# Will this change to a Trainium2 kernel pass its check?

The kernel runs 3 model parts in a row (ditl, santa, persimmon) on the 8 cores of one Trainium2 chip. It is written with Tile and Bass and kept as a source tree under src/, which a build step joins into one file. The check builds it, runs it in the instruction-level simulator with the race detector on, and compares the outputs with a reference. The source before the change passes.

## The change

~~~diff
--- /dev/null
+++ b/src/common/bias.py
@@ -0,0 +1,7 @@
+def load(eng, rows, vectors):
+    for i, vector in enumerate(vectors):
+        eng.dma_start(out=rows[32 * i : 32 * i + 1, :], in_=vector.unsqueeze(0))
+def start(nc, bank, ones, rows, i, cols, stop=False):
+    p = slice(32 * i, 32 * i + 1)
+    return nc.tensor.matmul(bank, ones[p, 0 : bank.shape[0]], rows[p, cols], start=True, stop=stop)
+
--- a/src/ditl/ffn.py
+++ b/src/ditl/ffn.py
@@ -1,3 +1,4 @@
+from src.common import bias
 from src.common.section import section
 from src.common.types import ACT
 from src.ditl import out
@@ -22,19 +23,20 @@
         s.free(s.pe, m.h2, *a.banks(4, 5, 6, 7))
         s.free(s.act, m.hid, m.bmod, *a.banks(4, 5, 6, 7))
 def down(env, m):
-    nc, a = env.nc, env.arena
-    out.base(env, m, m.x1, m.gate1, m.bd)
+    nc, a, c = env.nc, env.arena, env.consts
     fold.weights(env, env.santa)
     with section(env, "a_down", 1) as s:
+        for nb in range(2):
+            bias.start(nc, a.bank(nb), c.ones, m.brow, 2, slice(nb * 512, (nb + 1) * 512))
         for k in range(32):
             w = env.stream.get(f"a_down{k // 4}")
             for nb in range(2):
-                last = nc.tensor.matmul(a.bank(nb), m.hid[:, k, :], w[:, k % 4, nb * 512 : (nb + 1) * 512], start=k == 0, stop=k == 31)
+                last = nc.tensor.matmul(a.bank(nb), m.hid[:, k, :], w[:, k % 4, nb * 512 : (nb + 1) * 512], start=False, stop=k == 31)
             if k % 4 == 3:
                 s.pe.up(last)
                 s.free(s.pe, w)
         for nb in range(2):
-            out.residual(env, m, s, m.y, nb, a.bank(nb), m.gate1)
-        s.free(s.pe, m.hid, *a.banks(0, 1))
-        s.free(s.dve, m.tmp, m.xg, m.gate1, m.y, *a.banks(0, 1))
+            out.residual(env, m, s, m.y, m.x1, nb, a.bank(nb), m.gate1)
+        s.free(s.pe, m.hid, m.brow, c.ones, *a.banks(0, 1))
+        s.free(s.dve, m.tmp, m.x1, m.gate1, m.y, *a.banks(0, 1))
 
--- a/src/ditl/layer.py
+++ b/src/ditl/layer.py
@@ -51,7 +51,6 @@
         weights.out(env)
         weights.up(env, range(0, 8))
         mod.load_gates(env, m)
-        out.load(env, m)
         warm.up(env, 8, 7)
         attention.run(env, m)
         for g, mix in enumerate((m.mix0, m.mix1)):
@@ -61,7 +60,6 @@
         warm.up(env, 2, 7)
 def feed_forward_half(env, load_next):
     m = env.ditl
-    out.base(env, m, m.x, m.gate0, m.bo)
     out.run(env, m)
     mod.gate(env, m, 1, 0)
     env.stream.hold()
--- a/src/ditl/out.py
+++ b/src/ditl/out.py
@@ -1,20 +1,13 @@
-from src.common import norm
+from src.common import bias, norm
 from src.common.section import section
 from src.common.types import ADD, MUL
-from src.common.weights import broadcast
 from src.ditl import ln
-def load(env, m):
-    for name, dst in (("ditl_b_o", m.bo), ("ditl_b_down", m.bd)):
-        env.nc.sync.dma_start(out=dst[:], in_=broadcast(env.ins[name], 1024))
-def base(env, m, x, gate, bias):
-    env.nc.gpsimd.tensor_tensor(out=m.tmp[:], in0=gate[:], in1=bias[:], op=MUL)
-    env.nc.gpsimd.tensor_tensor(out=m.xg[:], in0=m.tmp[:], in1=x[:], op=ADD)
-def residual(env, m, s, out, nb, bank, gate):
+def residual(env, m, s, out, x, nb, bank, gate):
     nc, cols = env.nc, slice(nb * 512, nb * 512 + 512)
     nc.vector.wait_ge(s.pe.sem, s.pe.n)
     n = s.dve.up(nc.vector.tensor_tensor(out=m.tmp[:, cols], in0=bank, in1=gate[:, cols], op=MUL))
     nc.vector.wait_ge(s.dve.sem, n)
-    n = s.dve.up(nc.vector.tensor_tensor(out=out[:, cols], in0=m.tmp[:, cols], in1=m.xg[:, cols], op=ADD))
+    n = s.dve.up(nc.vector.tensor_tensor(out=out[:, cols], in0=m.tmp[:, cols], in1=x[:, cols], op=ADD))
     nc.vector.wait_ge(s.dve.sem, n)
     return n
 def run(env, m):
@@ -22,17 +15,19 @@
     ws = [env.stream.get(f"a_o{j}") for j in range(2)]
     with section(env, "a_out", 1) as s:
         for nb in range(2):
+            cols = slice(nb * 512, (nb + 1) * 512)
+            bias.start(nc, a.bank(nb), c.ones, m.brow, 1, cols)
             for r in range(8):
-                last = nc.tensor.matmul(a.bank(nb), m.mixes[:, r].rearrange("p g i -> p (g i)"), ws[r // 4][:, r % 4, nb * 512 : (nb + 1) * 512], start=r == 0, stop=r == 7)
+                last = nc.tensor.matmul(a.bank(nb), m.mixes[:, r].rearrange("p g i -> p (g i)"), ws[r // 4][:, r % 4, cols], start=False, stop=r == 7)
             s.pe.up(last)
             if nb == 0:
                 env.stream.go(nc.tensor)
-            residual(env, m, s, m.x1, nb, a.bank(nb), m.gate0)
-            norm.stats(nc, s, m.x1[:, nb * 512 : (nb + 1) * 512], m.work, nb)
-        s.free(s.pe, *ws, m.mixes)
+            residual(env, m, s, m.x1, m.x, nb, a.bank(nb), m.gate0)
+            norm.stats(nc, s, m.x1[:, cols], m.work, nb)
+        s.free(s.pe, *ws, m.mixes, m.brow, c.ones)
         ln.second(env, m, s)
         s.free(s.pe, m.xn, c.ident, *a.banks(0, 2))
-        s.free(s.dve, m.tmp, m.x1, m.xn, m.xg, m.gate0, m.work, m.cols, m.h2, *a.banks(0, 2))
+        s.free(s.dve, m.tmp, m.x, m.x1, m.xn, m.gate0, m.work, m.cols, m.h2, *a.banks(0, 2))
         s.free(s.act, m.h2, m.cols, *a.banks(2, 3))
         s.free(s.pool, m.work, c.minus_half)
 
--- a/src/ditl/plan.py
+++ b/src/ditl/plan.py
@@ -21,7 +21,7 @@
     "qo": ([128, 8, 128], BF16, A + 30 * KB),
     "ko": ([128, 8, 128], BF16, A + 32 * KB),
     "vo": ([128, 8, 128], BF16, A + 34 * KB),
-    "bv": ([128, 1024], BF16, A + 36 * KB),
+    "brow": ([128, 1024], BF16, A + 76 * KB),
     "q": ([128, 2, 2, 8, 64], BF16, A + 44 * KB),
     "k": ([128, 2, 8, 128], BF16, A + 48 * KB),
     "v": ([128, 8, 2, 65], BF16, A + 52 * KB),
@@ -32,11 +32,8 @@
     "mix1": ([128, 512], BF16, A + 59 * KB),
     "mixes": ([128, 8, 2, 64], BF16, A + 60 * KB),
     "h2": ([128, 8, 128], BF16, A + 62 * KB),
-    "bo": ([128, 1024], BF16, A + 64 * KB),
-    "bd": ([128, 1024], BF16, A + 66 * KB),
     "gate0": ([128, 1024], F32, A + 68 * KB),
     "gate1": ([128, 1024], F32, A + 72 * KB),
-    "xg": ([128, 1024], F32, A + 76 * KB),
     "tmp": ([128, 1024], F32, A + 80 * KB),
     "z0": ([8, 2048], BF16, A + 84 * KB),
     "z1": ([8, 4096], BF16, A + 88 * KB),
--- a/src/ditl/qkv.py
+++ b/src/ditl/qkv.py
@@ -1,8 +1,8 @@
+from src.common import bias
 from src.common.section import section
 from src.common.types import ACT, ADD
-from src.common.weights import broadcast
 def load(env, m):
-    env.nc.scalar.dma_start(out=m.bv[:], in_=broadcast(env.ins["ditl_b_v"], 1024))
+    bias.load(env.nc.scalar, m.brow, [env.ins[name][:] for name in ("ditl_b_v", "ditl_b_o", "ditl_b_down")])
 def prepare(env, m):
     nc = env.nc
     for h, lo in ((0, 64), (1, 0)):
@@ -21,27 +21,30 @@
                     w = ws[k // 4][:, k % 4, (4 * half + i) * 128 : (4 * half + i + 1) * 128]
                     last = nc.tensor.matmul(ps[:, i * 128 : (i + 1) * 128], w, m.h[:, k, :], start=k == 0, stop=k == 7)
             n, pairs = s.pe.up(last), slice(4 * half, 4 * half + 4)
-            bias = m.bmod[:, first + 4 * half : first + 4 * half + 4]
+            col = m.bmod[:, first + 4 * half : first + 4 * half + 4]
             if half == 0:
                 nc.vector.wait_ge(s.pe.sem, n)
-                s.dve.up(nc.vector.tensor_tensor(out=out[:, pairs, :], in0=ps.rearrange("p (s t) -> p s t", s=4), in1=bias.unsqueeze(2).broadcast_to([128, 4, 128]), op=ADD))
+                s.dve.up(nc.vector.tensor_tensor(out=out[:, pairs, :], in0=ps.rearrange("p (s t) -> p s t", s=4), in1=col.unsqueeze(2).broadcast_to([128, 4, 128]), op=ADD))
             else:
                 nc.scalar.wait_ge(s.pe.sem, n)
                 for i in range(4):
-                    s.act.up(nc.scalar.activation(out[:, 4 + i, :], ps[:, i * 128 : (i + 1) * 128], ACT.Identity, bias=bias[:, i : i + 1]))
+                    s.act.up(nc.scalar.activation(out[:, 4 + i, :], ps[:, i * 128 : (i + 1) * 128], ACT.Identity, bias=col[:, i : i + 1]))
         s.free(s.pe, m.h, *ws, *a.banks(*banks))
         s.free(s.dve, out, m.bmod, *a.banks(banks[0]))
         s.free(s.act, out, m.bmod, *a.banks(banks[1]))
 def values(env, m):
-    nc, a = env.nc, env.arena
+    nc, a, c = env.nc, env.arena, env.consts
     ws = [env.stream.get(f"a_v{j}") for j in range(2)]
     with section(env, "a_v") as s:
         for half in range(2):
             ps, cols = a.bank(6 + half), slice(512 * half, 512 * half + 512)
+            bias.start(nc, ps, c.ones, m.brow, 0, cols)
             for k in range(8):
-                last = nc.tensor.matmul(ps, m.h[:, k, :], ws[k // 4][:, k % 4, cols], start=k == 0, stop=k == 7)
-            nc.vector.wait_ge(s.pe.sem, s.pe.up(last))
-            s.dve.up(nc.vector.tensor_tensor(out=m.vo[:, 4 * half : 4 * half + 4, :].rearrange("p s f -> p (s f)"), in0=ps, in1=m.bv[:, cols], op=ADD))
-        s.free(s.pe, m.h, *ws, *a.banks(6, 7))
-        s.free(s.dve, m.vo, m.bv, *a.banks(6, 7))
+                last = nc.tensor.matmul(ps, m.h[:, k, :], ws[k // 4][:, k % 4, cols], start=False, stop=k == 7)
+            eng, up, copy = ((nc.vector, s.dve, nc.vector.tensor_copy), (nc.scalar, s.act, nc.scalar.copy))[half]
+            eng.wait_ge(s.pe.sem, s.pe.up(last))
+            up.up(copy(m.vo[:, 4 * half : 4 * half + 4, :].rearrange("p s f -> p (s f)"), ps))
+        s.free(s.pe, m.h, m.brow, c.ones, *ws, *a.banks(6, 7))
+        s.free(s.dve, m.vo, *a.banks(6))
+        s.free(s.act, m.vo, *a.banks(7))
 
--- a/src/persimmon/ln.py
+++ b/src/persimmon/ln.py
@@ -6,8 +6,6 @@
 def run(env, m, x):
     nc, c, a = env.nc, env.consts, env.arena
     with section(env, "c_ln") as s:
-        for i in range(4):
-            s.dve.up(nc.vector.bn_stats(out=m.work[ROWS, 6 * i : 6 * i + 6], in_=x[ROWS, i * 512 : (i + 1) * 512]))
         n = norm.normalise(nc, s, m.xn[ROWS], x[ROWS], m.work, 4, cfg.EPS, c.minus_half, ROWS)[-1]
         nc.tensor.wait_ge(s.dve.sem, n)
         ps = a.bank(0).bitcast(BF16)[:, 0 : 16 * 48]
--- a/src/santa/ffn.py
+++ b/src/santa/ffn.py
@@ -31,21 +31,23 @@
                 for k in range(cfg.HID):
                     last = nc.tensor.matmul(bank, hid[:, k, t * 128 : (t + 1) * 128], ws[k // 2][:, k % 2, nb * 512 : (nb + 1) * 512], start=k == 0, stop=k == cfg.HID - 1)
                 return last
-            groups.run(matmuls, (nc.vector, s.dve, lambda bank: [nc.vector.tensor_copy(part[:, t, :], bank)]))
+            groups.run(matmuls, (nc.scalar, s.act, lambda bank: [nc.scalar.copy(part[:, t, :], bank)]))
             s.free(s.pe, a.psum[groups.banks[t % 2]])
-            s.free(s.dve, a.psum[groups.banks[t % 2]])
+            s.free(s.act, a.psum[groups.banks[t % 2]])
         s.free(s.pe, hid, *ws)
-        s.free(s.dve, part)
-def base(env, m):
-    env.nc.gpsimd.tensor_tensor(out=m.x1[:], in0=m.x1[:], in1=m.bd[:], op=ADD)
-def add_up(env, m, g, nb, which):
+        s.free(s.act, part)
+def add_up(env, m, g, nb, which, stats=None):
     nc, a, fold, rows = env.nc, env.arena, env.consts.fold, slice(64 * g, 64 * g + 48)
     z, ps, cols = getattr(m, f"z{nb}"), env.arena.bank(4 + nb % 2), slice(nb * 512, (nb + 1) * 512)
     with section(env, f"b_sum{g}{nb}", which) as s:
         for t in range(3):
             last = nc.tensor.matmul(ps[rows], fold[:, t, :], z[:, t, :], start=t == 0, stop=t == 2)
         nc.vector.wait_ge(s.pe.sem, s.pe.up(last))
-        s.dve.up(nc.vector.tensor_tensor(out=m.y[rows, cols], in0=ps[rows], in1=m.x1[rows, cols], op=ADD))
+        n = s.dve.up(nc.vector.tensor_tensor(out=m.y[rows, cols], in0=ps[rows], in1=m.x1[rows, cols], op=ADD))
+        if stats is not None:
+            nc.vector.wait_ge(s.dve.sem, n)
+            s.dve.up(nc.vector.bn_stats(out=stats[rows, 6 * nb : 6 * nb + 6], in_=m.y[rows, cols]))
+            s.free(s.dve, stats)
         s.free(s.pe, z, fold, *a.banks(4 + nb % 2))
         s.free(s.dve, m.y, m.x1, *a.banks(4 + nb % 2))
 
--- a/src/santa/layer.py
+++ b/src/santa/layer.py
@@ -35,17 +35,18 @@
         warm.up(env, 12, 3)
         qkv.queries(env, m)
         qkv.order(env, m)
-        out.prepare(env, m, x)
         attention.run(env, m)
         for g, mix in ((1, m.mix1), (0, m.mix0)):
             exchange.scatter(cc, 3, m.mixes[:, :, :, 64 * g : 64 * g + 48], mix[:], "R p h (S i) -> S p R h i", wait=g == 0, acquire=m.mixes[:])
     warm.up(env, 8, 3)
     at = {name: env.pack_b.at[name][0] for name in env.pack_b.at}
-    with tc.collective(replica_groups=ALL, shared_outs=[m.h2s0[:], m.h2s1[:]], sems=2) as cc:
-        out.run(env, m, (at["g_m"], at["b_m"]))
+    with tc.collective(replica_groups=ALL, shared_outs=[env.y0_all[:, :, :], m.h2s0[:], m.h2s1[:]], sems=3) as cc:
+        ditl.finish(env, cc, 2)
+        out.run(env, m, x, (at["g_m"], at["b_m"]))
         exchange.gather(cc, 0, m.h2s1[:], m.h2[:, 1], "R p k i -> S p R k i")
         exchange.gather(cc, 1, m.h2s0[:], m.h2[:, 0], "R p k i -> S p R k i")
     env.b_up = at["b_up"]
+    out.add_bias(env, m)
     for j in range(3):
         persimmon.turn_keys(env, j)
     warm.up(env, 6, 7)
@@ -54,7 +55,7 @@
     exchange.scatter(cc, slot, getattr(m, f"z{nb}")[:], (m.part0, m.part1)[nb % 2][:], "R (S i) t f -> S (R i) t f", i=16)
 def add_up(env, cc, slot, g, nb, which):
     m, cols = env.santa, slice(nb * 512, (nb + 1) * 512)
-    ffn.add_up(env, m, g, nb, which)
+    ffn.add_up(env, m, g, nb, which, env.persimmon.work if g else None)
     exchange.gather(cc, slot, env.y1[g][nb], m.y[64 * g : 64 * g + 48, cols], "R p f -> S R p f")
 def store(env, g, nb):
     cols = slice(nb * 512, (nb + 1) * 512)
@@ -63,54 +64,53 @@
     tc, m = env.tc, env.santa
     env.stream.hold()
     weights.down(env)
-    ffn.base(env, m)
-    with tc.collective(replica_groups=ALL, shared_outs=[m.z0[:], m.z1[:], m.z2[:], m.z3[:], env.y0_all[:, :, :], env.y1[1][0:3]], sems=8) as cc:
+    with tc.collective(replica_groups=ALL, shared_outs=[m.z0[:], m.z1[:], m.z2[:], m.z3[:], env.y1[1][0:2]], sems=6) as cc:
         for part in range(4):
             ffn.up(env, m, 1, part, env.b_up)
-            if part == 0:
-                ditl.finish(env, cc, 7)
-            elif part == 2:
+            if part == 1:
                 ditl.store(env)
-            elif part == 3:
                 persimmon.load_late(env)
         for nb in range(4):
             ffn.down(env, m, 1, nb)
             send(env, cc, nb, nb)
-            if nb:
-                add_up(env, cc, 3 + nb, 1, nb - 1, (nb + 1) % 2)
             if nb > 1:
-                store(env, 1, nb - 2)
+                add_up(env, cc, 2 + nb, 1, nb - 2, nb % 2)
 def block_0(env):
     tc, m, c = env.tc, env.santa, env.persimmon
-    with tc.collective(replica_groups=ALL, shared_outs=[c.hs[:], env.y1[1][3], m.z0[:]], sems=3) as cc:
+    with tc.collective(replica_groups=ALL, shared_outs=[c.hs[:], env.y1[1][2:4], m.z0[:], m.z1[:]], sems=5) as cc:
         ffn.up(env, m, 0, 0, env.b_up)
-        add_up(env, cc, 1, 1, 3, 1)
+        add_up(env, cc, 1, 1, 2, 1)
+        add_up(env, cc, 2, 1, 3, 0)
+        ffn.up(env, m, 0, 1, env.b_up)
         persimmon.norm(env)
-        ffn.up(env, m, 0, 1, env.b_up)
         persimmon.share(env, cc, 0)
+        store(env, 1, 0)
+        store(env, 1, 1)
+        ffn.up(env, m, 0, 2, env.b_up)
+        ffn.up(env, m, 0, 3, env.b_up)
         store(env, 1, 2)
-        ffn.up(env, m, 0, 2, env.b_up)
         store(env, 1, 3)
         persimmon.project(env)
-        ffn.up(env, m, 0, 3, env.b_up)
+        ffn.down(env, m, 0, 0)
+        send(env, cc, 3, 0)
         persimmon.score(env)
-        ffn.down(env, m, 0, 0)
-        send(env, cc, 2, 0)
-    with tc.collective(replica_groups=ALL, shared_outs=[c.mixes[:], c.ys[:], m.z1[:], m.z2[:], m.z3[:], env.y1[0][:, :, :, :]], sems=9) as cc:
+        ffn.down(env, m, 0, 1)
+        send(env, cc, 4, 1)
+    with tc.collective(replica_groups=ALL, shared_outs=[c.mixes[:], c.ys[:], m.z2[:], m.z3[:], env.y1[0][:, :, :, :]], sems=8) as cc:
         persimmon.weigh(env)
         persimmon.mix(env, cc, 0)
-        ffn.down(env, m, 0, 1)
-        send(env, cc, 2, 1)
-        add_up(env, cc, 5, 0, 0, 0)
+        ffn.down(env, m, 0, 2)
+        send(env, cc, 2, 2)
+        add_up(env, cc, 4, 0, 0, 0)
         persimmon.output(env, cc, 1)
-        for nb in (2, 3):
-            ffn.down(env, m, 0, nb)
-            send(env, cc, nb + 1, nb)
-            add_up(env, cc, nb + 4, 0, nb - 1, (nb + 1) % 2)
-            if nb == 2:
-                persimmon.finish(env)
-            store(env, 0, nb - 2)
-        add_up(env, cc, 8, 0, 3, 0)
+        ffn.down(env, m, 0, 3)
+        send(env, cc, 3, 3)
+        add_up(env, cc, 5, 0, 1, 1)
+        store(env, 0, 0)
+        persimmon.finish(env)
+        add_up(env, cc, 6, 0, 2, 0)
+        store(env, 0, 1)
+        add_up(env, cc, 7, 0, 3, 1)
         store(env, 0, 2)
         store(env, 0, 3)
 
--- a/src/santa/out.py
+++ b/src/santa/out.py
@@ -1,35 +1,40 @@
-from src.common import norm
+from src.common import bias, norm
 from src.common.section import section
 from src.common.types import ADD
-from src.common.weights import broadcast
 from src.santa import ln
 def load(env, m):
-    for name, dst in (("santa_b_o", m.bo), ("santa_b_down", m.bd)):
-        env.nc.sync.dma_start(out=dst[:], in_=broadcast(env.ins[name], 2048))
-def prepare(env, m, x):
-    nc = env.nc
-    for b in range(2):
-        cols = slice(b * 1024, (b + 1) * 1024)
-        nc.gpsimd.tensor_tensor(out=m.x1[:, cols], in0=m.bo[:, cols], in1=x[:], op=ADD)
-def run(env, m, cols):
+    halves = [env.ins[name][h : h + 1024] for name in ("santa_b_o", "santa_b_down") for h in (0, 1024)]
+    bias.load(env.nc.sync, m.brow, halves)
+def run(env, m, x, cols):
     nc, a, c = env.nc, env.arena, env.consts
     ws = [env.stream.get(f"b_o{j}") for j in range(8)]
     with section(env, "b_out", 1) as s:
         for nb in range(4):
-            bank, part = a.bank(4 + nb), slice(nb * 512, (nb + 1) * 512)
+            bank, part, half = a.bank(4 + nb), slice(nb * 512, (nb + 1) * 512), slice(nb % 2 * 512, (nb % 2 + 1) * 512)
+            bias.start(nc, bank, c.ones, m.brow, nb // 2, half)
             for k in range(16):
-                last = nc.tensor.matmul(bank, m.mixes[:, k // 2, k % 2, :], ws[k // 2][:, k % 2, part], start=k == 0, stop=k == 15)
+                last = nc.tensor.matmul(bank, m.mixes[:, k // 2, k % 2, :], ws[k // 2][:, k % 2, part], start=False, stop=k == 15)
                 if nb + k == 0:
                     env.stream.go(nc.tensor)
             nc.vector.wait_ge(s.pe.sem, s.pe.up(last))
-            n = s.dve.up(nc.vector.tensor_tensor(out=m.x1[:, part], in0=bank, in1=m.x1[:, part], op=ADD))
+            n = s.dve.up(nc.vector.tensor_tensor(out=m.x1[:, part], in0=bank, in1=x[:, half], op=ADD))
             nc.vector.wait_ge(s.dve.sem, n)
             norm.stats(nc, s, m.x1[:, part], m.work, nb)
-        s.free(s.pe, *ws, m.mixes, *a.banks(4, 5, 6, 7))
-        s.free(s.dve, *a.banks(4, 5, 6, 7))
+        s.free(s.pe, *ws, m.mixes, m.brow, c.ones, *a.banks(4, 5, 6, 7))
+        s.free(s.dve, x, *a.banks(4, 5, 6, 7))
         ln.second(env, m, s, cols)
         s.free(s.pe, m.xn2, c.ident, *a.banks(0, 2))
         s.free(s.dve, m.x1, m.xn2, m.work, m.cols, m.h2, *a.banks(0, 2))
         s.free(s.act, m.h2, m.cols, *a.banks(0, 2))
         s.free(s.pool, m.work, c.minus_half)
+def add_bias(env, m):
+    nc, a, c = env.nc, env.arena, env.consts
+    with section(env, "b_bd", 0) as s:
+        for nb in range(4):
+            part = slice(nb * 512, (nb + 1) * 512)
+            last = bias.start(nc, a.bank(4 + nb), c.ones, m.brow, 2 + nb // 2, slice(nb % 2 * 512, (nb % 2 + 1) * 512), stop=True)
+            nc.vector.wait_ge(s.pe.sem, s.pe.up(last))
+            s.dve.up(nc.vector.tensor_tensor(out=m.x1[:, part], in0=a.bank(4 + nb), in1=m.x1[:, part], op=ADD))
+        s.free(s.pe, m.brow, c.ones, *a.banks(4, 5, 6, 7))
+        s.free(s.dve, m.x1, *a.banks(4, 5, 6, 7))
 
--- a/src/santa/plan.py
+++ b/src/santa/plan.py
@@ -10,8 +10,7 @@
     "cols": ([128, 44], F32, T + 6688),
     "bias": ([128, 4], F32, T + 6880),
     "work": ([128, 64], F32, A + 8 * KB),
-    "bo": ([128, 2048], BF16, A + 67 * KB),
-    "bd": ([128, 2048], BF16, A + 71 * KB),
+    "brow": ([128, 1024], BF16, A + 67 * KB),
     "xn": ([128, 1024], BF16, A + 6 * KB),
     "xt": ([128, 2, 8, 48], BF16, A + 40 * KB),
     "xs0": ([128, 8, 8, 48], BF16, A + 12 * KB),
--- a/src/santa/qkv.py
+++ b/src/santa/qkv.py
@@ -24,13 +24,14 @@
         for g, xs in ((1, m.xs1), (0, m.xs0)):
             for h in range(2):
                 def matmuls(bank):
+                    if g + h == 0:
+                        env.stream.go(nc.tensor)
                     for k in range(8):
                         last = nc.tensor.matmul(bank[:, 0:384], m.wf[:, k, h * 128 : (h + 1) * 128], xs[:, :, k, :], start=k == 0, stop=k == 7)
                     return last
                 out, bias = m.q[:, h, g * 384 : (g + 1) * 384], m.bias[:, h : h + 1]
                 groups.run(matmuls, (nc.scalar, s.act, lambda bank: [nc.scalar.activation(out, bank[:, 0:384], ACT.Identity, bias=bias)]))
             s.free(s.pe, xs)
-        env.stream.go(nc.tensor)
         s.free(s.pe, m.wf, *a.banks(4, 5, 6, 7))
         s.free(s.act, m.q, m.bias, *a.banks(4, 5, 6, 7))
 def order(env, m):
~~~

## Review

The change replaces broadcast bias tiles by one-partition rows and matmuls against a ones tile, so the first matter is what that tile is. Which lines of src/ define or use ones, and what shape and partitions does the tile have?

~~~text
$ grep -rnE 'ones|brow|minus_half' src
src/ditl/mod.py:35:            last = nc.tensor.matmul(ps[:, i : i + 1], z[:, i * 128 : (i + 1) * 128], c.ones[0:8, 0:1], start=True, stop=True)
src/ditl/mod.py:41:        s.free(s.pe, z, c.ones, *env.arena.banks(0))
src/ditl/mod.py:49:            nc.tensor.matmul(bank, c.ones[0:8, :], m.z1[:, cols], start=True, stop=False)
src/ditl/mod.py:50:            n = s.pe.up(nc.tensor.matmul(bank, c.ones[0:1, :], m.bgate[:, g, half * 512 : (half + 1) * 512], start=False, stop=True))
src/ditl/mod.py:53:        s.free(s.pe, m.z1, m.bgate, c.ones, *a.banks(4, 5))
src/ditl/ln.py:7:    ready = norm.normalise(nc, s, m.xn[:], x[:], m.work, 2, cfg.EPS, c.minus_half)
src/ditl/ln.py:24:        s.free(s.dve, m.x, m.xn, m.work, c.minus_half)
src/ditl/ln.py:26:        s.free(s.pool, m.work, c.minus_half)
src/ditl/out.py:37:        s.free(s.pool, m.work, c.minus_half)
src/common/norm.py:4:def normalise(nc, s, out, x, work, groups, eps, minus_half, rows=slice(0, 128)):
src/common/norm.py:12:    n = s.pool.up(nc.gpsimd.tensor_tensor(out=r, in0=w[:, at + 2 : at + 3], in1=minus_half[rows], op=POW))
src/common/warm.py:6:            last = nc.tensor.matmul(ps, c.ones[:], c.blocks[:].rearrange("p b f -> p (b f)"), start=True, stop=True)
src/common/warm.py:8:        s.free(s.pe, c.ones, c.blocks, *env.arena.banks(bank))
src/common/consts.py:5:    "ones": ([P, P], BF16, 256),
src/common/consts.py:10:    "ones32": ([P, P], F32, 2560),
src/common/consts.py:11:    "minus_half": ([P, 1], F32, 3072),
src/common/consts.py:25:    nc.gpsimd.memset(c.ones[:], 1.0)
src/common/consts.py:26:    nc.gpsimd.memset(c.ones32[:], 1.0)
src/common/consts.py:27:    nc.gpsimd.memset(c.minus_half[:], -0.5)
src/common/consts.py:28:    pick(out=c.ident[:], in_=c.ones[:], pattern=[[-1, P]], compare_op=mybir.AluOpType.is_equal, fill=0.0, base=0, channel_multiplier=1)
src/common/consts.py:29:    pick(out=c.ident32[:], in_=c.ones32[:], pattern=[[-1, P]], compare_op=mybir.AluOpType.is_equal, fill=0.0, base=0, channel_multiplier=1)
src/common/consts.py:32:            pick(out=c.blocks[lo : lo + 64, b, :], in_=c.ones[lo : lo + 64, :], pattern=[[0, P]],
src/santa/ln.py:12:        ready = norm.normalise(nc, s, m.xn[:], x[:], m.work, 2, cfg.EPS, c.minus_half)[-1]
src/santa/ln.py:19:        s.free(s.dve, x, m.xn, m.work, m.xt, c.minus_half, *a.banks(0))
src/santa/ln.py:22:        s.free(s.pool, m.work, c.minus_half)
src/santa/ln.py:25:    ready = norm.normalise(nc, s, m.xn2[:], m.x1[:], m.work, 4, cfg.EPS, c.minus_half)
src/santa/attention.py:29:            last = nc.tensor.matmul(bank[:, lo:384], c.ones[:], m.mb[:, index, lo:384], start=False, stop=True)
src/santa/attention.py:61:        s.free(s.pe, m.q, m.kt, m.v, m.pt, m.mw, m.mb, m.mixq, c.ident, c.ones, c.causal, c.causal_t, *everything)
src/santa/out.py:34:        s.free(s.pool, m.work, c.minus_half)
src/persimmon/values.py:13:            last = nc.tensor.matmul(sums[:, 0:192].rearrange("p (g n) -> p g n", n=8), c.ones[:], m.px[:, :, i, :], start=i == 0, stop=i == 8)
src/persimmon/values.py:14:        last = nc.tensor.matmul(sums[:, 192:384].rearrange("p (g n) -> p g n", n=8), c.ones[:], m.px[:, :, 8, :], start=False, stop=True, skip_group_check=True)
src/persimmon/values.py:46:        s.free(s.pe, m.v, m.px, m.u, c.ident, c.ones, c.stack, *a.banks(0, 2))
src/persimmon/ln.py:11:        n = norm.normalise(nc, s, m.xn[ROWS], x[ROWS], m.work, 4, cfg.EPS, c.minus_half, ROWS)[-1]
src/persimmon/ln.py:24:        s.free(s.pool, m.work, c.minus_half)
src/persimmon/rotate.py:16:        s.pool.up(nc.gpsimd.tensor_tensor(out=r, in0=ss, in1=c.minus_half[0:48].broadcast_to([48, 8]), op=POW))
src/persimmon/rotate.py:50:        s.free(s.pool, m.ss, c.minus_half)
~~~

The tile ones is 128 by 128 in BF16 (src/common/consts.py line 5), so rows at partitions 0, 32, 64 and 96 exist. What lies in ditl's arena at A + 64 KB to A + 80 KB, and how is a tile of the plan placed?

~~~text
$ cat -n src/ditl/plan.py | sed -n '1,70p'
1	from src.common.types import BF16, F32, KB
2	A = 4 * KB
3	TABLE = {
4	    "x": ([128, 1024], BF16, A),
5	    "x1": ([128, 1024], F32, A + 2 * KB),
6	    "xn": ([128, 1024], BF16, A + 6 * KB),
7	    "work": ([128, 64], F32, A + 8 * KB),
8	    "own": ([128, 32], F32, A + 8 * KB + 256),
9	    "cond": ([128, 1], BF16, A + 8 * KB + 384),
10	    "th": ([128, 1], F32, A + 8 * KB + 416),
11	    "sc": ([128, 1], BF16, A + 8 * KB + 448),
12	    "cols": ([128, 48], F32, A + 8 * KB + 480),
13	    "bmod": ([128, 96], F32, A + 8 * KB + 672),
14	    "rows": ([96, 128], BF16, A + 9 * KB + 32),
15	    "part0": ([16, 128], BF16, A + 9 * KB + 288),
16	    "part1": ([32, 128], BF16, A + 9 * KB + 544),
17	    "y": ([128, 1024], BF16, A + 10 * KB),
18	    "pt": ([128, 2, 8, 512], BF16, A + 12 * KB),
19	    "hid": ([128, 32, 128], BF16, A + 28 * KB),
20	    "h": ([128, 8, 128], BF16, A + 28 * KB),
21	    "qo": ([128, 8, 128], BF16, A + 30 * KB),
22	    "ko": ([128, 8, 128], BF16, A + 32 * KB),
23	    "vo": ([128, 8, 128], BF16, A + 34 * KB),
24	    "bv": ([128, 1024], BF16, A + 36 * KB),
25	    "q": ([128, 2, 2, 8, 64], BF16, A + 44 * KB),
26	    "k": ([128, 2, 8, 128], BF16, A + 48 * KB),
27	    "v": ([128, 8, 2, 65], BF16, A + 52 * KB),
28	    "mw": ([128, 4, 128], BF16, A + 54 * KB + 256),
29	    "mixq": ([128, 8, 128], BF16, A + 55 * KB + 256),
30	    "rec": ([128, 4, 4], F32, A + 57 * KB + 256),
31	    "mix0": ([128, 512], BF16, A + 58 * KB),
32	    "mix1": ([128, 512], BF16, A + 59 * KB),
33	    "mixes": ([128, 8, 2, 64], BF16, A + 60 * KB),
34	    "h2": ([128, 8, 128], BF16, A + 62 * KB),
35	    "bo": ([128, 1024], BF16, A + 64 * KB),
36	    "bd": ([128, 1024], BF16, A + 66 * KB),
37	    "gate0": ([128, 1024], F32, A + 68 * KB),
38	    "gate1": ([128, 1024], F32, A + 72 * KB),
39	    "xg": ([128, 1024], F32, A + 76 * KB),
40	    "tmp": ([128, 1024], F32, A + 80 * KB),
41	    "z0": ([8, 2048], BF16, A + 84 * KB),
42	    "z1": ([8, 4096], BF16, A + 88 * KB),
43	    "bgate": ([1, 2, 1024], BF16, A + 96 * KB),
44	}
~~~

The same question is asked for the second plan, in which brow moves to A + 67 KB: which tiles of santa lie in A + 67 KB to A + 75 KB, beside the removed bo and bd?

~~~text
$ cat -n src/santa/plan.py | sed -n '1,60p'
1	from src.common.types import BF16, F32, KB
2	A = 4 * KB
3	T = A + 196 * KB
4	TABLE = {
5	    "wf": ([128, 8, 512], BF16, A + 44 * KB),
6	    "ga": ([128, 2, 2, 8], BF16, A + 58 * KB + 512),
7	    "ga32": ([128, 2, 2, 8], F32, A + 58 * KB + 576),
8	    "fold": ([128, 2, 256], F32, A + 59 * KB),
9	    "rows": ([44, 128], BF16, A + 96 * KB),
10	    "cols": ([128, 44], F32, T + 6688),
11	    "bias": ([128, 4], F32, T + 6880),
12	    "work": ([128, 64], F32, A + 8 * KB),
13	    "bo": ([128, 2048], BF16, A + 67 * KB),
14	    "bd": ([128, 2048], BF16, A + 71 * KB),
15	    "xn": ([128, 1024], BF16, A + 6 * KB),
16	    "xt": ([128, 2, 8, 48], BF16, A + 40 * KB),
17	    "xs0": ([128, 8, 8, 48], BF16, A + 12 * KB),
18	    "xs1": ([128, 8, 8, 48], BF16, A + 18 * KB),
19	    "kv": ([128, 2, 96], BF16, A + 42 * KB),
20	    "kvs": ([128, 8, 2, 96], BF16, A + 24 * KB),
21	    "q": ([128, 2, 768], BF16, A + 28 * KB),
22	    "kt": ([128, 768], BF16, A + 31 * KB),
23	    "vt": ([128, 768], BF16, A + 32 * KB + 512),
24	    "v": ([128, 6, 129], BF16, A + 34 * KB),
25	    "mixes": ([128, 8, 2, 128], BF16, A + 36 * KB),
26	    "mb": ([128, 4, 384], BF16, A + 55 * KB + 512),
27	    "mw": ([128, 4, 4], BF16, A + 54 * KB),
28	    "rec": ([128, 4, 4], F32, A + 54 * KB + 32),
29	    "pt": ([128, 2, 6, 384], BF16, A + 44 * KB),
30	    "mixq": ([128, 2, 3, 128], BF16, A + 61 * KB),
31	    "mix0": ([128, 2, 384], BF16, A + 64 * KB),
32	    "mix1": ([128, 2, 384], BF16, A + 65 * KB + 512),
33	    "x1": ([128, 2048], F32, A + 12 * KB),
34	    "xn2": ([128, 2048], BF16, A + 20 * KB),
35	    "h2": ([128, 2, 16, 48], BF16, A + 24 * KB),
36	    "h2s1": ([128, 8, 16, 48], BF16, A + 40 * KB),
37	    "h2s0": ([128, 8, 16, 48], BF16, A + 52 * KB),
38	    "hid0": ([128, 8, 384], BF16, A + 28 * KB),
39	    "hid1": ([128, 8, 384], BF16, A + 34 * KB),
40	    "part0": ([128, 3, 512], BF16, A + 20 * KB),
41	    "part1": ([128, 3, 512], BF16, A + 23 * KB),
42	    **{f"z{i}": ([128, 3, 512], BF16, A + (64 + 3 * i) * KB) for i in range(4)},
43	    "y": ([128, 2048], BF16, A + 4 * KB),
44	}
~~~

The ditl plan places brow (2 KB) at A + 76 KB, inside the freed span of xg and below tmp at A + 80 KB; the santa plan places brow at A + 67 KB to A + 69 KB, which is the start of z1 (64 + 3 KB). When are those tiles opened and closed, and what do collectives do with z1?

~~~text
$ cat -n src/santa/layer.py | sed -n '1,80p'
1	from src.common import exchange, warm
2	from src.common.types import ALL
3	from src.ditl import layer as ditl
4	from src.persimmon import layer as persimmon
5	from src.persimmon import weights as persimmon_weights
6	from src.santa import attention, ffn, fold, ln, out, plan, qkv, weights
7	def load(env):
8	    env.santa = env.arena.table("b", plan.TABLE)
9	    env.pack_b = fold.load(env, env.santa)
10	    env.nc.gpsimd.memset(env.santa.mixes[:], 0.0)
11	def early(env):
12	    nc, m = env.nc, env.santa
13	    env.pack_b.turn(nc, env.arena.bank(3), env.consts.ident)
14	    fold.bias(env, m)
15	    weights.out(env, range(4))
16	def attention_half(env):
17	    tc, m, x = env.tc, env.santa, env.ditl.y
18	    warm.up(env, 6, 7)
19	    ln.first(env, m, x)
20	    env.pack_b.out(env.nc, m.cols[:], "b_q", "b_m")
21	    fold.bias_out(env, m)
22	    with tc.collective(replica_groups=ALL, shared_outs=[m.xs0[:], m.xs1[:], m.kvs[:], m.mixes[:]], sems=4) as cc:
23	        exchange.gather(cc, 0, m.xs1[:], m.xt[:, 1], "R p k i -> S p R k i")
24	        qkv.keys_values(env, m)
25	        exchange.gather(cc, 2, m.kvs[:], m.kv[:], "R p k t -> S p R k t")
26	        exchange.gather(cc, 1, m.xs0[:], m.xt[:, 0], "R p k i -> S p R k i")
27	        attention.prepare(env, m)
28	        env.stream.hold()
29	        weights.out(env, range(4, 8))
30	        weights.up(env)
31	        out.load(env, m)
32	        persimmon.load(env)
33	        env.stream.hold()
34	        persimmon_weights.keys(env)
35	        warm.up(env, 12, 3)
36	        qkv.queries(env, m)
37	        qkv.order(env, m)
38	        out.prepare(env, m, x)
39	        attention.run(env, m)
40	        for g, mix in ((1, m.mix1), (0, m.mix0)):
41	            exchange.scatter(cc, 3, m.mixes[:, :, :, 64 * g : 64 * g + 48], mix[:], "R p h (S i) -> S p R h i", wait=g == 0, acquire=m.mixes[:])
42	    warm.up(env, 8, 3)
43	    at = {name: env.pack_b.at[name][0] for name in env.pack_b.at}
44	    with tc.collective(replica_groups=ALL, shared_outs=[m.h2s0[:], m.h2s1[:]], sems=2) as cc:
45	        out.run(env, m, (at["g_m"], at["b_m"]))
46	        exchange.gather(cc, 0, m.h2s1[:], m.h2[:, 1], "R p k i -> S p R k i")
47	        exchange.gather(cc, 1, m.h2s0[:], m.h2[:, 0], "R p k i -> S p R k i")
48	    env.b_up = at["b_up"]
49	    for j in range(3):
50	        persimmon.turn_keys(env, j)
51	    warm.up(env, 6, 7)
52	def send(env, cc, slot, nb):
53	    m = env.santa
54	    exchange.scatter(cc, slot, getattr(m, f"z{nb}")[:], (m.part0, m.part1)[nb % 2][:], "R (S i) t f -> S (R i) t f", i=16)
55	def add_up(env, cc, slot, g, nb, which):
56	    m, cols = env.santa, slice(nb * 512, (nb + 1) * 512)
57	    ffn.add_up(env, m, g, nb, which)
58	    exchange.gather(cc, slot, env.y1[g][nb], m.y[64 * g : 64 * g + 48, cols], "R p f -> S R p f")
59	def store(env, g, nb):
60	    cols = slice(nb * 512, (nb + 1) * 512)
61	    env.nc.sync.dma_start(out=env.outs[1][384 * g : 384 * g + 384, cols].rearrange("(r i) f -> r i f", i=48), in_=env.y1[g][nb])
62	def block_1(env):
63	    tc, m = env.tc, env.santa
64	    env.stream.hold()
65	    weights.down(env)
66	    ffn.base(env, m)
67	    with tc.collective(replica_groups=ALL, shared_outs=[m.z0[:], m.z1[:], m.z2[:], m.z3[:], env.y0_all[:, :, :], env.y1[1][0:3]], sems=8) as cc:
68	        for part in range(4):
69	            ffn.up(env, m, 1, part, env.b_up)
70	            if part == 0:
71	                ditl.finish(env, cc, 7)
72	            elif part == 2:
73	                ditl.store(env)
74	            elif part == 3:
75	                persimmon.load_late(env)
76	        for nb in range(4):
77	            ffn.down(env, m, 1, nb)
78	            send(env, cc, nb, nb)
79	            if nb:
80	                add_up(env, cc, 3 + nb, 1, nb - 1, (nb + 1) % 2)
~~~

block_1 and santa.attention_half show that z1 is filled by a scatter in block_1's collective, after the new add_bias reads brow. The change moves stream.go within qkv.queries. What do hold, go, load and get of the stream wait on?

~~~text
$ cat -n src/common/stream.py | sed -n '1,60p'
1	from src.common.types import BF16, KB
2	SLOT = 8 * KB
3	SLOTS = 12
4	RING = 104 * KB
5	CACHE = 80 * KB
6	class Stream:
7	    def __init__(self, env):
8	        self.env, self.loads = env, {}
9	        self.sems = [env.tc.alloc_semaphore(f"slot{i}") for i in range(SLOTS + 3)]
10	        self.gate, self.held, self.opened, self.passed = env.tc.alloc_semaphore("gate"), 0, 0, 0
11	    def hold(self):
12	        self.held += 1
13	    def go(self, engine):
14	        self.opened += 1
15	        engine.nop().then_inc(self.gate, 1)
16	    def load(self, name, shape, srcs, slot):
17	        at = RING + slot * SLOT if slot < SLOTS else CACHE + (slot - SLOTS) * SLOT
18	        t = self.env.arena.place(f"w_{name}", shape, BF16, at)
19	        parts, done, sem = srcs(t), {}, self.sems[slot]
20	        with self.env.tc.tile_critical(name=f"load_{name}", done=done):
21	            if self.passed < self.held:
22	                self.passed = self.held
23	                self.env.nc.sync.wait_ge(self.gate, self.held)
24	            for view, src in parts:
25	                self.env.nc.sync.dma_start(out=view, in_=src).then_inc(sem, 16)
26	            done[(sem, 16 * len(parts))] = [t[:]]
27	        self.loads[name] = t
28	        return t
29	    def get(self, name):
30	        return self.loads[name]
~~~

The change removes bn_stats from the Persimmon norm and puts it into add_up. The Persimmon norm depends on normalise, which ran after bn_stats in one section. Does normalise itself wait on the DVE semaphore before it reads work?

~~~text
$ cat -n src/common/norm.py | sed -n '1,40p'
1	from src.common.types import ADD, MUL, POW, SUB
2	def stats(nc, s, x, work, i):
3	    return s.dve.up(nc.vector.bn_stats(out=work[:, 6 * i : 6 * i + 6], in_=x))
4	def normalise(nc, s, out, x, work, groups, eps, minus_half, rows=slice(0, 128)):
5	    w, at = work[rows], 6 * groups
6	    nc.vector.wait_ge(s.dve.sem, s.dve.n)
7	    n = s.dve.up(nc.vector.bn_aggr(out=w[:, at : at + 2], in_=w[:, :at]))
8	    nc.vector.wait_ge(s.dve.sem, n)
9	    n = s.dve.up(nc.vector.tensor_scalar(out=w[:, at + 2 : at + 3], in0=w[:, at + 1 : at + 2], scalar1=eps, scalar2=None, op0=ADD))
10	    nc.gpsimd.wait_ge(s.dve.sem, n)
11	    r = w[:, at + 3 : at + 4]
12	    n = s.pool.up(nc.gpsimd.tensor_tensor(out=r, in0=w[:, at + 2 : at + 3], in1=minus_half[rows], op=POW))
13	    nc.vector.wait_ge(s.pool.sem, n)
14	    width = x.shape[-1]
15	    return [s.dve.up(nc.vector.tensor_scalar(out=out[:, i : i + 512], in0=x[:, i : i + 512], scalar1=w[:, at : at + 1], scalar2=r, op0=SUB, op1=MUL))
16	            for i in range(0, width, 512)]
17	def turn(nc, s, banks, cols, ident, ready):
18	    for k, (dst, src) in enumerate(zip(banks, cols)):
19	        if k % 4 == 0:
20	            nc.tensor.wait_ge(s.dve.sem, ready[k // 4])
21	        last = nc.tensor.transpose(dst, src, ident)
22	        if (k + 1) % 4 == 0:
23	            yield s.pe.up(last)
~~~

With bn_stats gone, normalise (norm.py line 6) waits for DVE count 0. In which library or docs files and lines are tile_critical and its done argument described?

~~~text
$ grep -rnE 'tile_critical|shared_outs|done=' docs
(library or docs, not printed)
~~~

Docs grep pointed to docs/trainium-docs/programming-models/02-tile.md lines 118 to 160 for sections with done. Which accesses does Tile order between such sections, and what happens to a tile that a section uses but does not list?

~~~text
$ cat -n docs/trainium-docs/programming-models/02-tile.md | sed -n '116,166p'
(library or docs, not printed)
~~~

The stats of add_up go into persimmon.work, whose address decides whether another live tile is overwritten. Santa's work of 256 bytes lies at A + 8 KB, and santa's brow lies at A + 67 KB. Where do the Persimmon tiles lie, and which of them lie at A + 67 KB to A + 69 KB?

~~~text
$ cat -n src/persimmon/plan.py | sed -n '4,50p'
4	TABLE = {
5	    "xn": ([128, 2048], BF16, A + 34 * KB),
6	    "h": ([128, 16, 48], BF16, A + 38 * KB),
7	    "hs": ([128, 8, 16, 48], BF16, A + 40 * KB),
8	    "t": ([128, 768], F32, A),
9	    "qkv": ([48, 3, 4, 64], F32, A),
10	    "qd": ([48, 4, 2, 64], BF16, A + 3 * KB),
11	    "v": ([48, 4, 64], BF16, A + 39 * KB + 512),
12	    "rot": ([48, 2, 4, 64], F32, A + 26 * KB),
13	    "t2": ([48, 2, 4, 64], F32, A + 10 * KB),
14	    "sel": ([128, 192, 8], F32, A + 40 * KB),
15	    "px": ([128, 24, 9, 8], BF16, A + 46 * KB),
16	    "rec": ([128, 192], F32, A + 50 * KB),
17	    "u": ([128, 192], BF16, A + 51 * KB),
18	    "vp": ([64, 192], F32, A + 34 * KB),
19	    "mixes": ([128, 8, 2, 48], BF16, A + 36 * KB + 512),
20	    "ys": ([48, 8, 256], BF16, A),
21	    "bias": ([48, 3, 256], BF16, T),
22	    "base": ([48, 256], F32, T + 1536),
23	    "xr": ([48, 256], BF16, T + 2560),
24	    "bo": ([48, 256], BF16, T + 3072),
25	    "y": ([48, 256], BF16, T + 2560),
26	    "qm": ([128, 24, 2, 8], BF16, T + 4096),
27	    "s9": ([128, 24, 9], F32, T + 4864),
28	    "p9": ([128, 24, 9], BF16, T + 5728),
29	    "e9": ([128, 24, 9], F32, A + 34 * KB + 768),
30	    "small": ([128, 4, 32], F32, A + 35 * KB + 608),
31	    "mix": ([128, 2, 48], BF16, A + 9 * KB + 256),
32	    "gb": ([128, 2, 16], BF16, A + 9 * KB + 448),
33	    "gains": ([48, 2, 64], BF16, A + 9 * KB + 512),
34	    "angle": ([48, 2, 16], BF16, A + 9 * KB + 768),
35	    "cf": ([48, 2, 64], F32, T + 3584),
36	    "sf": ([48, 2, 32], F32, A + 8 * KB + 512),
37	    "work": ([128, 32], F32, A + 8 * KB + 768),
38	    "ss": ([48, 24], F32, A + 9 * KB),
39	    "newc": ([48, 2, 4, 16], F32, T + 6176),
40	}
~~~

By the docs lines Tile orders, outside a section's body and at its edges, tensors that alloc_sbuf_tensor_at put on common bytes with different names, and the plans give brow no tenant that is written between its load and its last read. The matmul operands at partitions 32, 64 and 96 are still open, as are matmuls of different row groups in one accumulation. Which docs lines speak of start partition 96, of row groups, or of concurrent matmuls on one PSUM bank?

~~~text
$ grep -rnE '[Rr]ow.group|row tile|partition 96|0, 32, 64|0/32/64|32 ?\* ?row' docs
(library or docs, not printed)
~~~

Stream.load places slots 12 to 14 at CACHE = 80 KB plus 8 KB each, and brow of ditl lies at A + 76 KB = 4 KB + 76 KB = 80 KB, the start of slot 12. Stats written early into persimmon.work must survive until the Persimmon norm, and ditl's y must survive until out.run. Which Persimmon lines write work, t2, sel or px, or choose stream slots for the moved loads?

~~~text
$ grep -rnE 'm\.work|m\.t2|m\.rot|slot=|slots|section\(|stream\.' src/persimmon
src/persimmon/proj.py:6:    ws = [env.stream.get(f"c_w{n}") for n in "qkv"]
src/persimmon/proj.py:7:    with section(env, "c_proj", 1) as s:
src/persimmon/values.py:8:    with section(env, "c_values", 1) as s:
src/persimmon/values.py:17:            v = env.stream.get(f"c_v{g // 8}")
src/persimmon/ln.py:8:    with section(env, "c_ln") as s:
src/persimmon/ln.py:10:            s.dve.up(nc.vector.bn_stats(out=m.work[ROWS, 6 * i : 6 * i + 6], in_=x[ROWS, i * 512 : (i + 1) * 512]))
src/persimmon/ln.py:11:        n = norm.normalise(nc, s, m.xn[ROWS], x[ROWS], m.work, 4, cfg.EPS, c.minus_half, ROWS)[-1]
src/persimmon/ln.py:23:        s.free(s.dve, x, m.xn, m.work, m.t, m.h, m.gb, *a.banks(0))
src/persimmon/ln.py:24:        s.free(s.pool, m.work, c.minus_half)
src/persimmon/weights.py:4:        env.stream.load(f"c_k{j}", [128, 8, 512], lambda t, j=j: [(t[:], w[:, 8 * j : 8 * j + 8, :])], slot=12 + j)
src/persimmon/weights.py:8:        env.stream.load(f"c_v{j}", [128, 8, 512], lambda t, j=j: [(t[:], w[:, 8 * j : 8 * j + 8, :])], slot=8 + j)
src/persimmon/weights.py:11:        env.stream.load(f"c_w{n}", [128, 16, 256], lambda t, n=n: [(t[:], env.ins[f"persimmon_w_{n}"].rearrange("(p k) c -> p k c", k=16))], slot=9 + i)
src/persimmon/weights.py:13:    env.stream.load("c_o", [128, 16, 256], lambda t: [(t[:], env.ins["persimmon_w_o"].rearrange("(k p) c -> p k c", p=128))], slot=11)
src/persimmon/scores.py:5:    with section(env, "c_scores", 1) as s:
src/persimmon/scores.py:8:            kr, bank = env.stream.get(f"c_k{j}"), a.bank(j)
src/persimmon/rotate.py:6:    v, rot, t2 = m.qkv[:, 0:2], m.rot[:], m.t2[:]
src/persimmon/rotate.py:11:    with section(env, "c_rotate") as s:
src/persimmon/rotate.py:48:        s.free(s.dve, m.qkv, m.rot, m.t2, m.ss, m.qd, m.v, m.newc, m.cf, m.sf, m.qm, m.s9, c.parity, *a.banks(0, 2))
src/persimmon/softmax.py:8:    with section(env, "c_softmax") as s:
src/persimmon/out.py:10:    nc, a, w = env.nc, env.arena, env.stream.get("c_o")
src/persimmon/out.py:12:    with section(env, "c_out") as s:
src/persimmon/keys.py:5:    nc, a, c, kr = env.nc, env.arena, env.consts, env.stream.get(f"c_k{j}")
src/persimmon/keys.py:6:    with section(env, f"c_keys{j}", j % 2) as s:
~~~

The docs grep pointed to 01-tensor-engine.md lines 431 and 433 for row tiles at 0, 32, 64 and 96; line 433 says that two row tiles collide if they write one quadrant of one bank and nothing orders them. The last open PE question is whether the simulator reports an accumulation from partition 32, 64 or 96 that is followed by one from all rows in the same bank. Which lines of the libraries speak of row tiles or of pending matmuls in a bank?

~~~text
$ grep -rnE '[Rr]ow.tile|row_tile|row_grp|row_group|tile_row' lib/concourse
(library or docs, not printed)
~~~

The grep pointed to race_detector.pyi line 47, on matmuls of different row tiles writing one bank; its rule for a one-row tile beside all rows stays open. Does the changed kernel pass the check?

## Verdict

1. Bias tiles become rows added by a one-row matmul, Persimmon statistics move into add_up, and sends, stores and ditl.finish move.
2. Memory: ditl brow starts at 4 + 76 = 80 KB, the CACHE slot of c_k0 (stream.py 17, persimmon/weights.py 4), loaded at santa/layer.py 34. Santa brow shares bytes with z1. Outside a section's body and at its edges, Tile orders such aliases when their names differ (02-tile.md 154); add_bias precedes block_1's collective. Closed.
3. Persimmon work (A + 8 KB + 768) overlaps no santa tile in the printed plan. Tile orders add_up's writes before normalise (02-tile.md 153, 157). normalise now waits for count 0 (norm.py 6); whether 0 is accepted was not read. Open, likely harmless.
4. Gate: brow's DMA follows hold at santa/layer.py 28 and precedes the hold at 33; the go in queries comes before out.run's. Closed.
5. Slots: 0 to 2, 0 to 5, 0 to 4 and 0 to 7 fit sems of 3, 6, 5 and 8. Closed.
6. Greatest risk: rows at 32, 64 and 96 followed by all 128 rows in one bank. Partition starts are legal (01-tensor-engine.md 431). The tiles overlap, so they are likely ordered; race_detector.pyi 47 leaves this open. Weighed as passing.

Forecast: passes.

## The check

~~~text
tile_stack_ditl_santa_persimmon.py: 50 modules, 1636 lines
Relative error of output 0 in the simulator: 2.339e-03
Relative error of output 1 in the simulator: 4.624e-03
Relative error of output 2 in the simulator: 4.873e-03
1 passed
~~~

## What the pass rests on

The verdict run printed 1 passed, with errors of at most 4.873e-03 on three outputs. The wait between y's write and bn_stats in add_up is new, and the PE rule of race_detector.pyi line 47 was left open. What does the detector flag within one engine and between row tiles?

~~~text
$ cat -n lib/concourse/race_detector.pyi | sed -n '1,80p'
(library or docs, not printed)
~~~

The same wait is one candidate for the attempt. As src/ now holds the changed kernel, which lines of santa/ffn.py wait on a DVE count, and do they occur once?

~~~text
$ grep -rnE 'wait_ge|bn_stats|stats' src/santa/ffn.py
39:def add_up(env, m, g, nb, which, stats=None):
45:        nc.vector.wait_ge(s.pe.sem, s.pe.up(last))
47:        if stats is not None:
48:            nc.vector.wait_ge(s.dve.sem, n)
49:            s.dve.up(nc.vector.bn_stats(out=stats[rows, 6 * nb : 6 * nb + 6], in_=m.y[rows, cols]))
50:            s.free(s.dve, stats)
~~~

The stub shows PsumBankConflict for matmuls of different row tiles, without a definition of a row tile; line 48 of santa/ffn.py is the wait between y's write and bn_stats. Do the docs say that two DVE instructions, one writing what the next reads, race without a wait inside a section?

~~~text
$ grep -rnE 'same.engine|in-order|within one engine|read.after.write|RAW' docs/trainium-docs/programming-models
(library or docs, not printed)
~~~

02-tile.md line 118 showed that Tile adds no waits between instructions of a section, not even within one engine; it did not say what the detector reports. Line 48 of src/santa/ffn.py is the order between the write of y and the new bn_stats. Does the check report a race on y when that line is gone?

Line 48 of src/santa/ffn.py makes the Vector Engine wait for its own tensor_tensor, which writes m.y[rows, cols], before the bn_stats on the next line reads the same bytes. Both lie in one tile_critical section, where Tile adds no wait within an engine (02-tile.md line 118). The change moved these statistics here from section c_ln of src/persimmon/ln.py, which also holds normalise. Without the line, the read likely has no order behind the write, and the race detector should raise RaceCondition in section b_sum10, the first with g = 1.

~~~diff
--- a/src/santa/ffn.py
+++ b/src/santa/ffn.py
@@ -45,7 +45,6 @@
         nc.vector.wait_ge(s.pe.sem, s.pe.up(last))
         n = s.dve.up(nc.vector.tensor_tensor(out=m.y[rows, cols], in0=ps[rows], in1=m.x1[rows, cols], op=ADD))
         if stats is not None:
-            nc.vector.wait_ge(s.dve.sem, n)
             s.dve.up(nc.vector.bn_stats(out=stats[rows, 6 * nb : 6 * nb + 6], in_=m.y[rows, cols]))
             s.free(s.dve, stats)
         s.free(s.pe, z, fold, *a.banks(4 + nb % 2))
~~~

The kernel builds, and the run stops with a RaceCondition between tensor_tensor and bn_stats on the Vector Engine over the santa tile y, in block_1, likely in the first add_up with statistics.

~~~text
tile_stack_ditl_santa_persimmon.py: 50 modules, 1635 lines
E   concourse.bass_interp.WorkerRaceCondition: Worker process crashed during simulation: 1 (exit code 1), 2 (exit code 1), 3 (exit code 1), 4 (exit code 1), 5 (exit code 1), 6 (exit code 1), 7 (exit code 1), 8 (exit code 1)
E   Worker 1 raised bass_rust.RaceCondition: Single-core race (core 0)
E   READ(timed_kernel/b_y_1280) without proper synchronization with prior op WRITE(timed_kernel/b_y_1280) which is DVE instruction #189, but this READ is only synchronized with DVE instructions through #188.
E   Prior Instruction I-3097 : DVE TensorTensor wait:S[pe0]>=148 out=[dt.bfloat16@timed_kernel/b_y_1280_set+131072:[[2048, 48], [1, 512]]] in=[dt.float32@bank4_set+32768:[[512, 48], [1, 512]], dt.float32@timed_kernel/b_x1_1267_set+131072:[[2048, 48], [1, 512]]] op=AluOpType.add  update:S[dve0]++1 layer=timed_kernel
E   Current Instruction I-3098 : DVE BNStats out=[dt.float32@timed_kernel/c_work_2014_set+2048:[[32, 48], [1, 6]]] in=[dt.bfloat16@timed_kernel/b_y_1280_set+131072:[[2048, 48], [1, 512]]]  update:S[dve0]++1 layer=timed_kernel
E   Prior WRITE AP: PhysicalAccessPattern(ap=[[2048, 48], [1, 512]], offset=131072, dtype=dt.bfloat16, dynamic_ap_info=None, memref='timed_kernel/b_y_1280', memsetref='timed_kernel/b_y_1280_set', shape_register=None, bass_ap=None)
E   Current READ AP: PhysicalAccessPattern(ap=[[2048, 48], [1, 512]], offset=131072, dtype=dt.bfloat16, dynamic_ap_info=None, memref='timed_kernel/b_y_1280', memsetref='timed_kernel/b_y_1280_set', shape_register=None, bass_ap=None)
E   Shadow view of prior WRITE:1872
E   Shadow view of current READ:1872
E   Prior Instruction Traceback:
E     File "test_sim_stack_ditl_santa_persimmon.py", line 1161, in test_tile_stack_ditl_santa_persimmon
E       _rtest()
E     File "test_sim_stack_ditl_santa_persimmon.py", line 867, in test_tile_stack_ditl_santa_persimmon
E       _ret = tile_stack_ditl_santa_persimmon_kernel(tc, ins, outs)
E     File "src/main.py:23, in tile_stack_ditl_santa_persimmon_kernel
E       schedule__run(env)
E     File "src/schedule.py:9, in schedule__run
E       santa_layer__block_1(env)
E     File "src/santa/layer.py:77, in santa_layer__block_1
E       santa_layer__add_up(env, cc, 2 + nb, 1, nb - 2, nb % 2)
E     File "src/santa/layer.py:58, in santa_layer__add_up
E       santa_ffn__add_up(env, m, g, nb, which, env.persimmon.work if g else None)
E     File "src/santa/ffn.py:46, in santa_ffn__add_up
E       n = s.dve.up(nc.vector.tensor_tensor(out=m.y[rows, cols], in0=ps[rows], in1=m.x1[rows, cols], op=common_types__ADD))
E   Current Instruction Traceback:
E     File "test_sim_stack_ditl_santa_persimmon.py", line 1161, in test_tile_stack_ditl_santa_persimmon
E       _rtest()
E     File "test_sim_stack_ditl_santa_persimmon.py", line 867, in test_tile_stack_ditl_santa_persimmon
E       _ret = tile_stack_ditl_santa_persimmon_kernel(tc, ins, outs)
E     File "src/main.py:23, in tile_stack_ditl_santa_persimmon_kernel
E       schedule__run(env)
E     File "src/schedule.py:9, in schedule__run
E       santa_layer__block_1(env)
E     File "src/santa/layer.py:77, in santa_layer__block_1
E       santa_layer__add_up(env, cc, 2 + nb, 1, nb - 2, nb % 2)
E     File "src/santa/layer.py:58, in santa_layer__add_up
E       santa_ffn__add_up(env, m, g, nb, which, env.persimmon.work if g else None)
E     File "src/santa/ffn.py:48, in santa_ffn__add_up
E       s.dve.up(nc.vector.bn_stats(out=stats[rows, 6 * nb : 6 * nb + 6], in_=m.y[rows, cols]))
E   caused by RuntimeError: in instruction I-3098: OpDebugInfo(OpDebugInfoData { op_name: None, tensorizer_id: None, filename: Some("tile_stack_ditl_santa_persimmon.py"), lineno: Some(1306), bass_funcname: Some("santa_ffn__add_up"), kernel_name: Some("test_tile_stack_ditl_santa_persimmon:timed_kernel"), 
E   (The other workers' errors are in this exception's `raised`, and on stderr.)
1 failed
~~~

## Why

In src/santa/ffn.py, for g = 1, add_up now writes part of m.y with a Vector Engine tensor_tensor and reads the same rows and columns with bn_stats in one section. The wait on s.dve.sem between them orders that read. With the wait, the check printed 1 passed; without it, all eight workers crashed, and worker 1 reported RaceCondition on b_y: the write was DVE instruction #189, the read synchronized only through #188. The runs do not isolate the rest of the change, such as the brow rows, their one-row matmuls, and the moved sends and stores. To carry away: in these sections, a DVE read of bytes just written by DVE held with a wait for that write, as for tmp in residual before and after the change, and the read of y failed without one.

Read before the verdict: src/ditl/plan.py:1-70, src/santa/plan.py:1-60, src/santa/layer.py:1-80, src/common/stream.py:1-60, src/common/norm.py:1-40, docs/trainium-docs/programming-models/02-tile.md:116-166, src/persimmon/plan.py:4-50.
